# Will this change to a Trainium2 kernel pass its check?

The kernel runs 3 model parts in a row (persimmon, moonl, qwen317) on the 8 cores of one Trainium2 chip. It is written with Tile and Bass and kept as a source tree under src/, which a build step joins into one file. The check builds it, runs it in the instruction-level simulator with the race detector on, and compares the outputs with a reference. The source before the change passes.

## The change

~~~diff
--- a/src/common/places.py
+++ b/src/common/places.py
@@ -6,7 +6,7 @@
     "ident": _const(0, 256), "mask": _const(256, 256), "ones": _const(512, 256), "pick": _const(768, 32),
     "first_rows": _const(8096, 4096),
     "vec": _const(800, 480), "eps": (32 / 1024, 1280 / 1024, 1312 / 1024), "own16": _const(1344, 32), "own": _const(1376, 192),
-    "source": _const(9248, 96), "vec_rows": _const(1632, 256), "vec_raw": _const(1888, 32), "vec_down": _const(1920, 64), "same32": _const(9344, 256), "pick_i": _const(2848, 1152),
+    "source": _const(9248, 96), "vec_rows": _const(1632, 256), "vec_raw": _const(1888, 32), "vec_down": _const(1920, 64), "pick_i": _const(2848, 1152),
     "stats": (160 / 1024, *((2144 + 160 * i) / 1024 for i in range(4))),
     "rows": _const(4000, 4096),
     "x_own": _const(8096, 4096),
@@ -49,7 +49,7 @@
     "k_past": (4, A + 10, W + 106.5, W + 84, W + 110.5), "v_past": (16, W),
     "q_kT": (8, W + 16, A + 24), "q_w_qkv": (16, W + 60), "q_w_o": (8, W + 76),
     "q_x_own": (0.75, A + 9.25), "q_mine": (1 / 32, A + 9), "q_xT_own": (0.375, W + 119), "q_xT": _const(4000, 3072), "q_yT": (0.375, W + 119.5),
-    "q_sqT": (3, W + 121), "q_h": (1, W + 31), "q_hi": (1, W + 32), "q_lo": (1, W + 33), "q_part": (1, W + 35), "q_arrived": (8, W + 36), "q_y2": (1, W + 44), "q_one": (0.125, W + 45),
+    "q_sqT": (3, W + 121), "q_h": (4, W + 31), "q_part": (1, W + 35), "q_arrived": (8, W + 36), "q_y2": (1, W + 44), "q_one": (0.125, W + 45),
     "q_qk": (1, W + 45.125), "q_u": (1, W + 46.125), "q_t": (1, W + 28), "q_sq2": (1, W + 29), "q_qkv": (0.75, W + 30),
     "q_qm": (1, A + 10), "q_p": (1, A + 11), "q_pT": (1, A + 12), "q_dot": (0.5, A + 13), "q_fresh": (0.0625, A + 13.5),
     "q_mix": (0.1875, A + 13.625),
--- a/src/qwen317/attention.py
+++ b/src/qwen317/attention.py
@@ -30,7 +30,7 @@
     nc.vector.tensor_scalar(plan.fresh[:], plan.own_row[:], one[:, 16:17], one[:, 18:19], ALU.mult, ALU.mult)
 def mix(ctx, plan):
     nc = ctx.nc
-    ring, pT = Banks(ctx, "q_pT", [4, 1]), ctx.tile("q_pT", [P, c.ST, c.ROWS], BF)
+    ring, pT = Banks(ctx, "q_pT", [4, 0]), ctx.tile("q_pT", [P, c.ST, c.ROWS], BF)
     for k, on in ((0, "act"), (2, "dve")):
         ps = ring.next([P, 2, c.ROWS], BF)
         for a in range(2):
--- a/src/qwen317/heads.py
+++ b/src/qwen317/heads.py
@@ -3,18 +3,9 @@
 from src.common.types import ACT, ALU, BF, F32
 from src.qwen317 import config as c
 def project(ctx, plan):
-    plan.four = Banks(ctx, "q_qkv", [5]).next([c.ROWS, 4 * c.HEAD], F32)
+    ps = Banks(ctx, "q_qkv", [5]).next([c.ROWS, 4, c.HEAD], F32)
     for k in range(c.KT):
-        g = k % c.GROUPS
-        ctx.nc.tensor.matmul(plan.four[32 * g : 32 * g + 32, :], plan.h[:, k, :], plan.w_qkv[:, k, :], start=k < c.GROUPS,
-                             stop=k >= c.KT - c.GROUPS)
-def add_groups(ctx, plan):
-    nc, hi, lo = ctx.nc, *(ctx.tile(name, [c.ROWS, 4 * c.HEAD], BF) for name in ("q_hi", "q_lo"))
-    nc.scalar.copy(hi[:], plan.four[:])
-    nc.vector.tensor_tensor(lo[:], plan.four[:], hi[:], ALU.subtract)
-    ps = Banks(ctx, "q_qkv", [7]).next([c.ROWS, 4, c.HEAD], F32)
-    for n, half in enumerate((hi, lo)):
-        nc.tensor.matmul(ps[:].rearrange("p a c -> p (a c)"), plan.same[:], half[:], start=n == 0, stop=n == 1)
+        ctx.nc.tensor.matmul(ps[:], plan.h[:, k, :], plan.w_qkv[:, k, :], start=k == 0, stop=k == c.KT - 1)
     return ps
 def norm_and_turn(ctx, plan, ps):
     nc, one = ctx.nc, plan.one
--- a/src/qwen317/loads.py
+++ b/src/qwen317/loads.py
@@ -15,9 +15,11 @@
     ctx.stream.rows(plan.w_o, ctx.ins["qwen317_w_o"], order="(k p) c -> p k c")
 def cache(ctx, name):
     return ctx.ins[f"qwen317_{name}_past"].rearrange("b h (p s) e -> p b (h s) e", s=c.ST)
-def values(ctx, plan):
-    plan.v_past = ctx.tile("v_past", [P, c.BATCH, c.ST, c.HEAD], BF)
-    ctx.stream.load(plan.v_past, *((plan.v_past[:, b : b + 8], cache(ctx, "v")[:, b : b + 8]) for b in (0, 8)))
+def values(ctx, plan, half):
+    if half == 0:
+        plan.v_past = ctx.tile("v_past", [P, c.BATCH, c.ST, c.HEAD], BF)
+    some = slice(8 * half, 8 * half + 8)
+    ctx.stream.load(plan.v_past, (plan.v_past[:, some], cache(ctx, "v")[:, some]))
 def keys(ctx, quarter):
     k_past = ctx.tile("k_past", [P, 4, c.ST, c.HEAD], BF)
     ctx.stream.load(k_past, (k_past[:], cache(ctx, "k")[:, 4 * quarter : 4 * quarter + 4]))
@@ -48,10 +50,6 @@
     by_four = plan.own_row[:].rearrange("p (d e f) -> p d e f", d=2, f=4)
     for n in range(c.GROUPS):
         where(by_four[:, :, :, n], [[-16, 2], [-4, 4]], -33 * n, 1, ALU.not_equal, 1.0)
-    plan.same = ctx.tile("same32", [P, P], BF)
-    g.memset(plan.same[:], 0.0)
-    for n in range(1 - c.GROUPS, c.GROUPS):
-        where(plan.same[:], [[-1, P]], 32 * n, 1, ALU.not_equal, 1.0)
     g.memset(plan.head[:], 0.0)
     for n in range(c.ROWS // 16):
         block = ctx.tile("head_block", [P, 1], F32)
--- a/src/qwen317/take.py
+++ b/src/qwen317/take.py
@@ -27,12 +27,12 @@
     for r in range(CORES):
         nc.tensor.matmul(ps[:], ctx.const.ident[:], plan.xT[:, r, :], start=r == 0, stop=r == CORES - 1)
     y = ctx.tile("q_yT", [P, n], BF)
-    plan.h, plan.squares = ctx.tile("q_h", [P, c.KT, c.PAIR], BF), ctx.tile("q_sqT", [P, BLOCKS, c.ROWS], BF)
+    plan.h, plan.squares = ctx.tile("q_h", [P, c.KT, c.ROWS], BF), ctx.tile("q_sqT", [P, BLOCKS, c.ROWS], BF)
     by_block, times = (lambda tile: tile[:].rearrange("p (k b) -> p k b", b=c.BATCH)), c.ROWS // c.BATCH
     for k in range(c.KT):
         if k == 4:
             nc.vector.tensor_copy(y[:], ps[:])
-        values = by_block(ps if k < 4 else y)[:, k % BLOCKS, :].unsqueeze(1).broadcast_to([P, c.HEADS_A_KEY, c.BATCH])
+        values = by_block(ps if k < 4 else y)[:, k % BLOCKS, :].unsqueeze(1).broadcast_to([P, times, c.BATCH])
         nc.vector.tensor_scalar_mul(plan.h[:, k, :].rearrange("p (r b) -> p r b", b=c.BATCH), values, ctx.const.col("qwen317_g_a", k))
     nc.scalar.activation(plan.squares[:].rearrange("p k (r b) -> p k r b", b=c.BATCH),
                          by_block(y).unsqueeze(2).broadcast_to([P, BLOCKS, times, c.BATCH]), ACT.Square)
--- a/src/schedule.py
+++ b/src/schedule.py
@@ -90,8 +90,7 @@
     output.store(plan.hg_arrived)
     ctx.stage()
     q_loads.weights(ctx, after, "kv")
-    q_loads.values(ctx, after)
-    q_loads.output(ctx, after)
+    q_loads.values(ctx, after, 0)
     m_up.run(ctx, plan)
     ctx.stage()
 def moonl_ends_and_qwen(ctx, before, plan):
@@ -99,13 +98,16 @@
     m_down.begin(ctx, before)
     with ctx.tc.manual_schedule(engines=ENGINES):
         take.part(ctx, plan, before.hid_last, before.w_down)
+        ctx.stream.hold(plan.arrived)
+        q_loads.values(ctx, plan, 1)
+        q_loads.output(ctx, plan)
         out.prepare(ctx, plan)
         m_down.tile(ctx, before, 0)
         m_down.tile(ctx, before, 1)
         take.total(ctx, plan)
-        q_heads.project(ctx, plan)
+        ps = q_heads.project(ctx, plan)
         take.norm(ctx, plan)
-        q_heads.norm_and_turn(ctx, plan, q_heads.add_groups(ctx, plan))
+        q_heads.norm_and_turn(ctx, plan, ps)
         m_down.send(ctx, before, "m_down", (0, 1), ctx.trigger)
         m_down.tile(ctx, before, 4)
         m_down.send(ctx, before, "m_down_2", (4,))
@@ -118,8 +120,9 @@
         q_attention.softmax(ctx, plan, s)
         m_down.tile(ctx, before, 3, ("act",))
         m_down.send(ctx, before, "m_down_3", (2, 3))
-        m_down.collect(ctx, before, (4,))()
+        add = m_down.collect(ctx, before, (4,))
         q_attention.mix(ctx, plan)
+        add()
         out.begin(ctx, plan, before.y)
         out.send(ctx, plan, before.y)
         m_down.collect(ctx, before, (2, 3))()
~~~

## Review

The change alters memory places, the q_pT bank list, the projection groups, the value loads and the order in src/schedule.py. What order of stages, loads and engine work does src/schedule.py set before the change?

~~~text
$ cat -n src/schedule.py | sed -n '60,139p'
60	        latent.squares(ctx, plan, a)
61	    if a == latent.CHUNKS - 1:
62	        latent.norm(ctx, plan)
63	def moonl(ctx, plan, after, finish_before):
64	    latent.turn_own(ctx, plan)
65	    latent.project(ctx, plan)
66	    with ctx.tc.manual_schedule(engines={mybir.EngineType.PE}):
67	        query.run(ctx, plan, lambda: latent.turn_all(ctx, plan))
68	        finish_before()
69	    output = exchange.Publish(ctx, "0", 0, plan.y0, [(0, p.TILES)])
70	    output.send()
71	    ctx.stream.hold(plan.lat_arrived)
72	    keys = [q_loads.keys(ctx, quarter) for quarter in range(4)]
73	    m_loads.gate_up(ctx, plan)
74	    m_loads.down(ctx, plan)
75	    q_loads.weights(ctx, after, "q")
76	    m_attention.run(ctx, plan)
77	    m_attention.lift(ctx, plan)
78	    ctx.stage()
79	    m_oproj.run(ctx, plan)
80	    ctx.stage()
81	    ring = Banks(ctx, "kT", [2, 3])
82	    for quarter in range(4):
83	        q_loads.turn_keys(ctx, after, quarter, keys[quarter], ring)
84	        if quarter == 0:
85	            m_oproj.residual(ctx, plan)
86	    ctx.stage()
87	    take.prepare(ctx, after, plan.x3_hi, plan.x3_lo)
88	    ctx.stage()
89	    ctx.stream.hold(plan.hg_arrived)
90	    output.store(plan.hg_arrived)
91	    ctx.stage()
92	    q_loads.weights(ctx, after, "kv")
93	    q_loads.values(ctx, after)
94	    q_loads.output(ctx, after)
95	    m_up.run(ctx, plan)
96	    ctx.stage()
97	def moonl_ends_and_qwen(ctx, before, plan):
98	    ctx.const.log_and_exp(ctx)
99	    m_down.begin(ctx, before)
100	    with ctx.tc.manual_schedule(engines=ENGINES):
101	        take.part(ctx, plan, before.hid_last, before.w_down)
102	        out.prepare(ctx, plan)
103	        m_down.tile(ctx, before, 0)
104	        m_down.tile(ctx, before, 1)
105	        take.total(ctx, plan)
106	        q_heads.project(ctx, plan)
107	        take.norm(ctx, plan)
108	        q_heads.norm_and_turn(ctx, plan, q_heads.add_groups(ctx, plan))
109	        m_down.send(ctx, before, "m_down", (0, 1), ctx.trigger)
110	        m_down.tile(ctx, before, 4)
111	        m_down.send(ctx, before, "m_down_2", (4,))
112	        q_attention.queries(ctx, plan)
113	        m_down.collect(ctx, before, (0, 1))()
114	        exchange.publish(ctx, "1_a", 1, before.y, [(0, 2)])
115	        ctx.stage()
116	        m_down.tile(ctx, before, 2, ("act",))
117	        s = q_attention.scores(ctx, plan)
118	        q_attention.softmax(ctx, plan, s)
119	        m_down.tile(ctx, before, 3, ("act",))
120	        m_down.send(ctx, before, "m_down_3", (2, 3))
121	        m_down.collect(ctx, before, (4,))()
122	        q_attention.mix(ctx, plan)
123	        out.begin(ctx, plan, before.y)
124	        out.send(ctx, plan, before.y)
125	        m_down.collect(ctx, before, (2, 3))()
126	        exchange.publish(ctx, "1_b", 1, before.y, [(2, 4)], direct=True)
127	        warm.pe(ctx, 4, before.w_down[:, 0, :512], 2)
128	        out.store(ctx, plan)
129	def run(ctx):
130	    first, second = Persimmon(), Moonl()
131	    finish, third = persimmon(ctx, first, second)
132	    moonl(ctx, second, third, finish)
133	    moonl_ends_and_qwen(ctx, second, third)
~~~

The order was shown: before the change v_past and w_o load at lines 93 and 94, ahead of m_up.run; the change moves half of v_past and w_o behind stream.hold. The diff of places.py has the old q_h at W + 31 for 1 KB and q_part at W + 35, so the 4 KB q_h would end exactly where q_part begins. How does heads.py use h, w_qkv and banks 5 and 7?

~~~text
$ cat -n src/qwen317/heads.py | sed -n '1,60p'
1	from src.common import norms
2	from src.common.arena import Banks
3	from src.common.types import ACT, ALU, BF, F32
4	from src.qwen317 import config as c
5	def project(ctx, plan):
6	    plan.four = Banks(ctx, "q_qkv", [5]).next([c.ROWS, 4 * c.HEAD], F32)
7	    for k in range(c.KT):
8	        g = k % c.GROUPS
9	        ctx.nc.tensor.matmul(plan.four[32 * g : 32 * g + 32, :], plan.h[:, k, :], plan.w_qkv[:, k, :], start=k < c.GROUPS,
10	                             stop=k >= c.KT - c.GROUPS)
11	def add_groups(ctx, plan):
12	    nc, hi, lo = ctx.nc, *(ctx.tile(name, [c.ROWS, 4 * c.HEAD], BF) for name in ("q_hi", "q_lo"))
13	    nc.scalar.copy(hi[:], plan.four[:])
14	    nc.vector.tensor_tensor(lo[:], plan.four[:], hi[:], ALU.subtract)
15	    ps = Banks(ctx, "q_qkv", [7]).next([c.ROWS, 4, c.HEAD], F32)
16	    for n, half in enumerate((hi, lo)):
17	        nc.tensor.matmul(ps[:].rearrange("p a c -> p (a c)"), plan.same[:], half[:], start=n == 0, stop=n == 1)
18	    return ps
19	def norm_and_turn(ctx, plan, ps):
20	    nc, one = ctx.nc, plan.one
21	    qk, u, t, sq = (ctx.tile(name, [c.ROWS, 2, c.HEAD], F32) for name in ("q_qk", "q_u", "q_t", "q_sq2"))
22	    plan.qkv = ctx.tile("q_qkv", [c.ROWS, 3, c.HEAD], BF)
23	    nc.vector.tensor_scalar_mul(u[:, 0, :], ps[:, 1, :], plan.head[:, 1:2])
24	    nc.vector.scalar_tensor_tensor(qk[:, 0, :], ps[:, 0, :], plan.head[:, 0:1], u[:, 0, :], ALU.mult, ALU.add)
25	    nc.scalar.copy(qk[:, 1, :], ps[:, 2, :])
26	    for n in range(2):
27	        nc.scalar.activation(sq[:, n, :], qk[:, n, :], ACT.Square, scale=c.HEAD**-0.5, accum_out=one[:, 4 + n : 5 + n])
28	    norms.inverse_root(ctx, one[:, 6:8], one[:, 4:6], c.EPS, one[:, 1:2])
29	    nc.scalar.mul(plan.qkv[:, 2, :], ps[:, 3, :], one[:, 0:1])
30	    nc.vector.tensor_tensor(u[:], qk[:], plan.table[:, :, 0, :], ALU.mult)
31	    for lo, other in ((0, 64), (64, 0)):
32	        nc.vector.tensor_tensor(t[:, :, lo : lo + 64], qk[:, :, other : other + 64], plan.table[:, :, 1, lo : lo + 64], ALU.mult)
33	    nc.vector.tensor_tensor(u[:], u[:], t[:], ALU.add)
34	    for n in range(2):
35	        nc.vector.tensor_scalar(plan.qkv[:, n, :], u[:, n, :], one[:, 6 + n : 7 + n], one[:, 0:1], ALU.mult, ALU.mult)
~~~

The result showed project on bank 5 with groups of 32 rows and a sum in bank 7 via plan.same. The new code uses a three-dimensional output. How does take.py fill h, y and squares, and which banks does it take?

~~~text
$ cat -n src/qwen317/take.py | sed -n '1,70p'
1	from src.common import exchange
2	from src.common.arena import Banks
3	from src.common.types import ACT, ALU, BF, CORES, F32, P
4	from src.qwen317 import config as c
5	OWN = slice(64, 80)
6	BLOCKS = c.BEFORE // 128
7	def prepare(ctx, plan, hi, lo):
8	    nc, mine = ctx.nc, ctx.mem.bank("q_mine", [P, 1], F32, 1)
9	    nc.tensor.matmul(mine[:], ctx.const.ones[OWN, :], plan.source[OWN, 16:17], start=True, stop=True)
10	    factor, plan.residual = ctx.tile("q_mine", [P, 1], F32), ctx.tile("q_x_own", [P, BLOCKS, c.BATCH], F32)
11	    nc.vector.tensor_copy(factor[:], mine[:])
12	    nc.vector.tensor_tensor(plan.residual[:], hi[:, :, OWN], lo[:, :, OWN], ALU.add)
13	    nc.vector.tensor_scalar_mul(plan.residual[:], plan.residual[:], factor[:])
14	def part(ctx, plan, hid, w_down):
15	    nc = ctx.nc
16	    ps, count = Banks(ctx, "q_part", [1]).next([P, BLOCKS, c.BATCH], F32), hid.shape[1]
17	    for b in range(BLOCKS):
18	        cols = slice(128 * b, 128 * b + 128)
19	        for k in range(count):
20	            nc.tensor.matmul(ps[:, b, :], w_down[:, k, cols], hid[:, k, :], start=k == 0, stop=k == count - 1)
21	    own, plan.xT = ctx.tile("q_xT_own", [P, BLOCKS, c.BATCH], BF), ctx.tile("q_xT", [P, CORES, BLOCKS * c.BATCH], BF)
22	    nc.vector.scalar_tensor_tensor(own[:], ps[:], 0.5, plan.residual[:], ALU.mult, ALU.add)
23	    plan.arrived = exchange.gather(ctx, "take", plan.xT[:], own[:].rearrange("p k b -> p (k b)"))
24	def total(ctx, plan):
25	    nc, n = ctx.nc, BLOCKS * c.BATCH
26	    ps = Banks(ctx, "q_x", [4]).next([P, n], F32)
27	    for r in range(CORES):
28	        nc.tensor.matmul(ps[:], ctx.const.ident[:], plan.xT[:, r, :], start=r == 0, stop=r == CORES - 1)
29	    y = ctx.tile("q_yT", [P, n], BF)
30	    plan.h, plan.squares = ctx.tile("q_h", [P, c.KT, c.PAIR], BF), ctx.tile("q_sqT", [P, BLOCKS, c.ROWS], BF)
31	    by_block, times = (lambda tile: tile[:].rearrange("p (k b) -> p k b", b=c.BATCH)), c.ROWS // c.BATCH
32	    for k in range(c.KT):
33	        if k == 4:
34	            nc.vector.tensor_copy(y[:], ps[:])
35	        values = by_block(ps if k < 4 else y)[:, k % BLOCKS, :].unsqueeze(1).broadcast_to([P, c.HEADS_A_KEY, c.BATCH])
36	        nc.vector.tensor_scalar_mul(plan.h[:, k, :].rearrange("p (r b) -> p r b", b=c.BATCH), values, ctx.const.col("qwen317_g_a", k))
37	    nc.scalar.activation(plan.squares[:].rearrange("p k (r b) -> p k r b", b=c.BATCH),
38	                         by_block(y).unsqueeze(2).broadcast_to([P, BLOCKS, times, c.BATCH]), ACT.Square)
39	def norm(ctx, plan):
40	    nc, sums = ctx.nc, Banks(ctx, "q_ss", [6]).next([c.ROWS, 1], F32)
41	    one = plan.one = ctx.tile("q_one", [c.ROWS, 32], F32)
42	    for k in range(c.KT):
43	        nc.tensor.matmul(sums[:], plan.squares[:, k % BLOCKS, :], ctx.const.ones[:, 0:1], start=k == 0, stop=k == c.KT - 1)
44	    nc.scalar.activation(one[:, 2:3], sums[:], ACT.Ln, bias=ctx.const.eps[c.EPS][:], scale=1.0 / c.WIDTH)
45	    nc.scalar.activation(one[:, 0:1], one[:, 2:3], ACT.Exp, scale=-0.5)
46	    nc.scalar.activation(one[:, 1:2], one[:, 2:3], ACT.Exp, scale=-1.0)
~~~

The lines of take.py showed q_h written from bank 4 for k below 4. How does loads.py build values, output, keys and the head and own_row tables?

~~~text
$ cat -n src/qwen317/loads.py | sed -n '1,80p'
1	import concourse.bass as bass
2	from src.common import evac
3	from src.common.arena import Banks
4	from src.common.stream import small
5	from src.common.types import ALU, BF, F32, OWN, P
6	from src.qwen317 import config as c
7	def weights(ctx, plan, names):
8	    if names == "q":
9	        plan.w_qkv = ctx.tile("q_w_qkv", [P, c.KT, 512], BF)
10	    at = {"q": (0, 256), "k": (256, 384), "v": (384, 512)}
11	    ctx.stream.load(plan.w_qkv, *((plan.w_qkv[:, :, slice(*at[name])], ctx.ins[f"qwen317_w_{name}"].rearrange("(k p) c -> p k c", p=P))
12	                                  for name in names))
13	def output(ctx, plan):
14	    plan.w_o = ctx.tile("q_w_o", [P, c.HEADS_A_KEY, c.WIDTH], BF)
15	    ctx.stream.rows(plan.w_o, ctx.ins["qwen317_w_o"], order="(k p) c -> p k c")
16	def cache(ctx, name):
17	    return ctx.ins[f"qwen317_{name}_past"].rearrange("b h (p s) e -> p b (h s) e", s=c.ST)
18	def values(ctx, plan):
19	    plan.v_past = ctx.tile("v_past", [P, c.BATCH, c.ST, c.HEAD], BF)
20	    ctx.stream.load(plan.v_past, *((plan.v_past[:, b : b + 8], cache(ctx, "v")[:, b : b + 8]) for b in (0, 8)))
21	def keys(ctx, quarter):
22	    k_past = ctx.tile("k_past", [P, 4, c.ST, c.HEAD], BF)
23	    ctx.stream.load(k_past, (k_past[:], cache(ctx, "k")[:, 4 * quarter : 4 * quarter + 4]))
24	    return k_past
25	def turn_keys(ctx, plan, quarter, k_past, ring):
26	    if quarter == 0:
27	        plan.kT = [ctx.tile("q_kT", [P, 8, c.PAST], BF) for _ in range(2)]
28	    for b in range(0, 4, 2):
29	        ps = ring.next([P, 2, c.PAST], BF)
30	        for a in range(2):
31	            for s in range(c.ST):
32	                ctx.nc.tensor.transpose(ps[:, a, 128 * s : 128 * s + 128], k_past[:, b + a, s, :], ctx.const.ident[:])
33	        at = 4 * (quarter % 2) + b
34	        evac.copy(ctx, plan.kT[quarter // 2][:, at : at + 2, :], ps[:])
35	def masks(ctx, plan):
36	    g = ctx.nc.gpsimd
37	    plan.of_batch, plan.source = ctx.tile("of_batch", [P, c.BATCH, c.PAIR], BF), ctx.tile("source", [P, 3 * OWN], BF)
38	    plan.own_row, plan.head = ctx.tile("own_row", [P, c.PAIR], BF), ctx.tile("head", [P, 2], F32)
39	    def where(tile, pattern, base, row, op=ALU.is_equal, fill=0.0):
40	        g.affine_select(tile, tile, pattern=pattern, compare_op=op, fill=fill, base=base, channel_multiplier=row)
41	    g.memset(plan.of_batch[:], 1.0)
42	    for d in range(c.HEADS_A_KEY):
43	        where(plan.of_batch[:, :, 16 * d : 16 * d + 16], [[1, 16], [-1, 16]], 0, 0)
44	    g.memset(plan.source[:], 0.0)
45	    pid, rows = ctx.nc.sync.partition_id(), slice(OWN * c.SOURCE, OWN * c.SOURCE + OWN)
46	    small(ctx, plan.source[64:80, OWN : 2 * OWN], ctx.const.ident[rows, bass.ds(pid * OWN, OWN)], "sync")
47	    g.memset(plan.own_row[:], 0.0)
48	    by_four = plan.own_row[:].rearrange("p (d e f) -> p d e f", d=2, f=4)
49	    for n in range(c.GROUPS):
50	        where(by_four[:, :, :, n], [[-16, 2], [-4, 4]], -33 * n, 1, ALU.not_equal, 1.0)
51	    plan.same = ctx.tile("same32", [P, P], BF)
52	    g.memset(plan.same[:], 0.0)
53	    for n in range(1 - c.GROUPS, c.GROUPS):
54	        where(plan.same[:], [[-1, P]], 32 * n, 1, ALU.not_equal, 1.0)
55	    g.memset(plan.head[:], 0.0)
56	    for n in range(c.ROWS // 16):
57	        block = ctx.tile("head_block", [P, 1], F32)
58	        g.memset(block[:], 1.0)
59	        where(block[:], [[0, 1]], -16 * n, 1, ALU.is_ge)
60	        where(block[:], [[0, 1]], 16 * n + 15, -1, ALU.is_ge)
61	        g.tensor_tensor(plan.head[:, n % 2 : n % 2 + 1], plan.head[:, n % 2 : n % 2 + 1], block[:], ALU.add)
62	def tables(ctx, plan):
63	    nc = ctx.nc
64	    plan.table = ctx.tile("q_table", [c.ROWS, 2, 2, c.HEAD], F32)
65	    raw = ctx.tile("q_raw", [c.ROWS, 4, c.HEAD], BF)
66	    for n, name in enumerate(("cos", "sin")):
67	        for half in range(2):
68	            small(ctx, raw[:, n, 64 * half : 64 * half + 64], ctx.ins[f"qwen317_{name}"].broadcast_to([c.ROWS, 64]), "gpsimd")
69	    for n, name in enumerate(("g_qn", "g_kn")):
70	        small(ctx, raw[:, 2 + n, :], ctx.ins[f"qwen317_{name}"].unsqueeze(0).broadcast_to([c.ROWS, c.HEAD]), "gpsimd")
71	    for n, factor in enumerate((c.SCALE, 1.0)):
72	        nc.vector.scalar_tensor_tensor(plan.table[:, n, 0, :], raw[:, 0, :], factor, raw[:, 2 + n, :], ALU.mult, ALU.mult)
73	        for half in range(2):
74	            lo, other = 64 * half, 64 - 64 * half
75	            nc.vector.scalar_tensor_tensor(plan.table[:, n, 1, lo : lo + 64], raw[:, 1, lo : lo + 64], factor * (2 * half - 1),
76	                                           raw[:, 2 + n, other : other + 64], ALU.mult, ALU.mult)
~~~

loads.py shows v_past and w_o loaded through ctx.stream. How do hold, load and rows of stream.py bind the transfers to a queue and to a wait?

~~~text
$ cat -n src/common/stream.py | sed -n '1,40p'
1	from concourse import mybir
2	from src.common.types import P
3	RING = 10
4	_SYNC = mybir.DependencyInfo(mybir.DependencyClass.Sync, mybir.DependencyReason.DATA)
5	class Stream:
6	    def __init__(self, ctx):
7	        self.ctx, self.behind, self.count = ctx, None, 0
8	        self.ring = [ctx.tc.alloc_semaphore(f"stream_{n}") for n in range(RING)]
9	    def hold(self, wait):
10	        self.behind = wait
11	    def load(self, tile, *pieces):
12	        tc, sem = self.ctx.tc, self.ring[self.count % RING]
13	        self.count += 1
14	        with tc.tile_critical(name=f"load_{self.count}", done={(sem, 16 * len(pieces)): [tile]}) as section:
15	            for out, in_ in pieces:
16	                self.ctx.nc.sync.dma_start(out=out, in_=in_).then_inc(sem, 16)
17	        if self.behind is not None:
18	            tc.add_manual_dep(section, self.behind.ins.name, _SYNC, reason="the exchange has the DMA engines")
19	    def rows(self, tile, weight, step=None, order="(p k) c -> p k c", view=None):
20	        source, view = weight.rearrange(order, p=P), tile if view is None else view
21	        count = source.shape[1]
22	        step = step or count
23	        self.load(tile, *((view[:, k : k + step, :], source[:, k : k + step, :]) for k in range(0, count, step)))
24	def small(ctx, out, in_, queue="scalar"):
25	    return getattr(ctx.nc, queue).dma_start(out=out, in_=in_)
~~~

stream.py binds each load to semaphore count modulo 10 with done set to 16 for each piece, on the sync queue, behind the held wait. The change turns one v_past load into two and so moves w_o one slot on. The second bank of the ring of mix moves from bank 1 to bank 0 in the change. In which order do scores, softmax and mix read and write banks 4, 5 and 0 or 1?

~~~text
$ cat -n src/qwen317/attention.py | sed -n '1,60p'
1	from src.common import evac
2	from src.common.arena import Banks
3	from src.common.types import ACT, ALU, AX, BF, F32, P
4	from src.qwen317 import config as c
5	def queries(ctx, plan):
6	    nc, one = ctx.nc, plan.one
7	    ps = Banks(ctx, "q_qT", [5]).next([P, c.ROWS], BF)
8	    nc.tensor.transpose(ps[:], plan.qkv[:, 0, :], ctx.const.ident[:])
9	    plan.qm, dot = ctx.tile("q_qm", [P, c.BATCH, c.PAIR], BF), ctx.tile("q_dot", [c.ROWS, c.HEAD], F32)
10	    nc.vector.tensor_tensor(plan.qm[:], ps[:, : c.PAIR].unsqueeze(1).broadcast_to([P, c.BATCH, c.PAIR]), plan.of_batch[:], ALU.mult)
11	    nc.vector.tensor_tensor(dot[:], plan.qkv[:, 0, :], plan.qkv[:, 1, :], ALU.mult)
12	    nc.vector.reduce_sum(one[:, 12:13], dot[:], axis=AX.X)
13	def scores(ctx, plan):
14	    s = Banks(ctx, "q_s", [4]).next([c.ROWS, c.PAST], F32)
15	    for b in range(c.BATCH):
16	        g = b % c.GROUPS
17	        ctx.nc.tensor.matmul(s[32 * g : 32 * g + 32, :], plan.qm[:, b, :], plan.kT[b // 8][:, b % 8, :], start=b < c.GROUPS,
18	                             stop=b >= c.BATCH - c.GROUPS)
19	    return s
20	def softmax(ctx, plan, s):
21	    nc, one = ctx.nc, plan.one
22	    plan.p, plan.fresh = ctx.tile("q_p", [c.ROWS, c.PAST], BF), ctx.tile("q_fresh", [c.ROWS, c.PAIR], BF)
23	    nc.vector.reduce_max(one[:, 13:14], s[:], axis=AX.X)
24	    nc.vector.tensor_scalar(one[:, 14:15], one[:, 13:14], one[:, 12:13], -1.0, ALU.max, ALU.mult)
25	    nc.scalar.activation(plan.p[:], s[:], ACT.Exp, bias=one[:, 14:15], scale=1.0, accum_out=one[:, 15:16])
26	    nc.scalar.activation(one[:, 16:17], one[:, 12:13], ACT.Exp, bias=one[:, 14:15], scale=1.0)
27	    nc.vector.tensor_tensor(one[:, 17:18], one[:, 15:16], one[:, 16:17], ALU.add)
28	    nc.vector.reciprocal(one[:, 18:19], one[:, 17:18])
29	    nc.vector.tensor_scalar_mul(plan.p[:], plan.p[:], one[:, 18:19])
30	    nc.vector.tensor_scalar(plan.fresh[:], plan.own_row[:], one[:, 16:17], one[:, 18:19], ALU.mult, ALU.mult)
31	def mix(ctx, plan):
32	    nc = ctx.nc
33	    ring, pT = Banks(ctx, "q_pT", [4, 1]), ctx.tile("q_pT", [P, c.ST, c.ROWS], BF)
34	    for k, on in ((0, "act"), (2, "dve")):
35	        ps = ring.next([P, 2, c.ROWS], BF)
36	        for a in range(2):
37	            nc.tensor.transpose(ps[:, a, :], plan.p[:, 128 * (k + a) : 128 * (k + a) + 128], ctx.const.ident[:])
38	        evac.copy(ctx, pT[:, k : k + 2, :], ps[:], on=on)
39	    out = Banks(ctx, "q_mix", [5]).next([P, 2, c.BATCH], F32)
40	    nc.tensor.matmul(out[:].rearrange("p d b -> p (d b)"), plan.qkv[:, 2, :], plan.fresh[:], start=True, stop=False)
41	    by_head = pT[:].rearrange("p k (g d b) -> p k g d b", g=c.GROUPS, d=2)
42	    for ks in ((0, 1), (2, 3)):
43	        for b in range(c.BATCH):
44	            for k in ks:
45	                nc.tensor.matmul(out[:, :, b], plan.v_past[:, b, k, :], by_head[:, k, b % c.GROUPS, :, b], start=False,
46	                                 stop=b == c.BATCH - 1 and k == c.ST - 1)
47	    plan.mix = ctx.tile("q_mix", [P, 5 * c.BATCH], BF)
48	    nc.gpsimd.memset(plan.mix[:], 0.0)
49	    evac.copy(ctx, plan.mix[:, 16:80].rearrange("p (d z b) -> p d z b", d=2, b=c.BATCH)[:, :, 0, :], out[:], on="act")
~~~

The printed order of src/schedule.py interleaves m_down tiles with the Qwen steps. Which banks and tiles do tile, send and collect of m_down use, and what waits do they set?

~~~text
$ cat -n src/moonl/down.py | sed -n '1,70p'
1	from src.common import order, sums
2	from src.common.arena import Banks
3	from src.common.exchange import Exchange
4	from src.common.pipeline import Pipeline
5	from src.common.types import ALU, BF, F32, OWN, P
6	from src.moonl import config as c
7	def begin(ctx, plan):
8	    plan.arrived = {i: ctx.tile("m_arrived", [P, c.WIDTH], BF) for i in range(c.TILES)}
9	    plan.y, plan.parts = ctx.tile("m_y1", [c.MY_TOKENS, c.WIDTH], BF), {}
10	    plan.pipe, plan.ring, plan.sums = Pipeline(ctx, "m_down"), Banks(ctx, "m_down", (0, 2, 3)), Banks(ctx, "m_sum", [6, 7, 1])
11	def tile(ctx, plan, i, engines=("act", "dve")):
12	    nc, part = ctx.nc, ctx.tile("m_part", [P, c.WIDTH], BF)
13	    banks = [plan.ring.next([P, 512], F32) for _ in range(c.WIDTH // 512)]
14	    with plan.pipe.section() as s:
15	        for a, y in enumerate(banks):
16	            cols = slice(512 * a, 512 * a + 512)
17	            for k in range(c.HT):
18	                last = nc.tensor.matmul(y[:], plan.hid[:, k, i].rearrange("p r j -> p (r j)"), plan.w_down[:, k, cols],
19	                                        start=k == 0, stop=k == c.HT - 1)
20	            engine = engines[(a + i) % len(engines)]
21	            s.wait(engine, "full", s.add("full", last))
22	            s.add(engine, nc.scalar.mul(part[:, cols], y[:], 0.5) if engine == "act" else nc.vector.tensor_scalar_mul(part[:, cols], y[:], 0.5))
23	        s.finish([plan.hid, plan.w_down], "full")
24	        s.finish([part, *banks], "act", "dve")
25	    plan.parts[i] = part
26	def send(ctx, plan, stream, tiles, behind=None):
27	    with Exchange(ctx, [plan.arrived[i][:] for i in tiles], stream) as ex:
28	        for i in tiles:
29	            ex.scatter(plan.arrived[i][:], plan.parts[i][:], "R (S j) f -> S (R j) f", j=OWN)
30	            if behind is not None:
31	                order.behind(ctx, ex.trigger, behind, "the decode layer's rows go first")
32	def collect(ctx, plan, tiles):
33	    n, lo, hi = c.MY_TOKENS, 32 * (OWN * min(tiles) // 32), OWN * (max(tiles) + 1)
34	    ys = [plan.sums.next([n, 512], F32) for _ in range(c.WIDTH // 512)]
35	    for a, y in enumerate(ys):
36	        sums.groups(ctx, y, lambda i: plan.arrived[i][:, 512 * a : 512 * a + 512], tiles, False)
37	    def add():
38	        for a, y in enumerate(ys):
39	            cols = slice(512 * a, 512 * a + 512)
40	            ctx.nc.vector.tensor_tensor(plan.y[lo:hi, cols], y[lo:hi, :], plan.x3[lo:hi, cols], ALU.add)
41	    return add
~~~

down.py takes banks 0, 2 and 3 for m_down and 6, 7 and 1 for m_sum; collect already takes its banks before mix. What engines does ENGINES contain, and who else could read what the change deletes?

~~~text
$ grep -rnE '^ENGINES|ENGINES =|stream\.|^BANK|BANK =|same32|q_kT|q_hi|q_lo|plan\.four' src
src/qwen317/loads.py:11:    ctx.stream.load(plan.w_qkv, *((plan.w_qkv[:, :, slice(*at[name])], ctx.ins[f"qwen317_w_{name}"].rearrange("(k p) c -> p k c", p=P))
src/qwen317/loads.py:15:    ctx.stream.rows(plan.w_o, ctx.ins["qwen317_w_o"], order="(k p) c -> p k c")
src/qwen317/loads.py:20:    ctx.stream.load(plan.v_past, *((plan.v_past[:, b : b + 8], cache(ctx, "v")[:, b : b + 8]) for b in (0, 8)))
src/qwen317/loads.py:23:    ctx.stream.load(k_past, (k_past[:], cache(ctx, "k")[:, 4 * quarter : 4 * quarter + 4]))
src/qwen317/loads.py:27:        plan.kT = [ctx.tile("q_kT", [P, 8, c.PAST], BF) for _ in range(2)]
src/qwen317/loads.py:51:    plan.same = ctx.tile("same32", [P, P], BF)
src/qwen317/heads.py:6:    plan.four = Banks(ctx, "q_qkv", [5]).next([c.ROWS, 4 * c.HEAD], F32)
src/qwen317/heads.py:9:        ctx.nc.tensor.matmul(plan.four[32 * g : 32 * g + 32, :], plan.h[:, k, :], plan.w_qkv[:, k, :], start=k < c.GROUPS,
src/qwen317/heads.py:12:    nc, hi, lo = ctx.nc, *(ctx.tile(name, [c.ROWS, 4 * c.HEAD], BF) for name in ("q_hi", "q_lo"))
src/qwen317/heads.py:13:    nc.scalar.copy(hi[:], plan.four[:])
src/qwen317/heads.py:14:    nc.vector.tensor_tensor(lo[:], plan.four[:], hi[:], ALU.subtract)
src/moonl/loads.py:10:    ctx.stream.rows(plan.w_kv, ctx.ins["moonl_w_kv"])
src/moonl/loads.py:11:    ctx.stream.rows(plan.w_q, ctx.ins["moonl_w_q"], 4, view=plan.w_q.rearrange("p k h e -> p k (h e)"))
src/moonl/loads.py:14:    ctx.stream.rows(plan.w_lift, ctx.ins["moonl_w_lift"], order="(k p) c -> p k c", view=plan.w_lift.rearrange("p k h e -> p k (h e)"))
src/moonl/loads.py:17:    ctx.stream.rows(tile, ctx.ins["moonl_w_o"][:, 512 * a : 512 * a + 512], order="(k p) c -> p k c")
src/moonl/loads.py:21:    ctx.stream.load(plan.w_gu, *((plan.w_gu[:, n], ctx.ins[f"moonl_w_{name}"].rearrange("(k p) c -> p k c", p=P))
src/moonl/loads.py:25:    ctx.stream.rows(plan.w_down, ctx.ins["moonl_w_down"], order="(k p) c -> p k c")
src/schedule.py:18:from src.qwen317 import loads as q_loads
src/schedule.py:40:    ctx.stream.hold(plan.hg_arrived)
src/schedule.py:46:    q_loads.masks(ctx, later := Qwen())
src/schedule.py:47:    q_loads.tables(ctx, later)
src/schedule.py:53:        ctx.stream.hold(before.sent[a])
src/schedule.py:71:    ctx.stream.hold(plan.lat_arrived)
src/schedule.py:72:    keys = [q_loads.keys(ctx, quarter) for quarter in range(4)]
src/schedule.py:75:    q_loads.weights(ctx, after, "q")
src/schedule.py:83:        q_loads.turn_keys(ctx, after, quarter, keys[quarter], ring)
src/schedule.py:89:    ctx.stream.hold(plan.hg_arrived)
src/schedule.py:92:    q_loads.weights(ctx, after, "kv")
src/schedule.py:93:    q_loads.values(ctx, after)
src/schedule.py:94:    q_loads.output(ctx, after)
src/common/warm.py:3:BANK = 7
src/common/arena.py:4:BANK = 2 * KB
src/common/places.py:9:    "source": _const(9248, 96), "vec_rows": _const(1632, 256), "vec_raw": _const(1888, 32), "vec_down": _const(1920, 64), "same32": _const(9344, 256), "pick_i": _const(2848, 1152),
src/common/places.py:50:    "q_kT": (8, W + 16, A + 24), "q_w_qkv": (16, W + 60), "q_w_o": (8, W + 76),
src/common/places.py:52:    "q_sqT": (3, W + 121), "q_h": (1, W + 31), "q_hi": (1, W + 32), "q_lo": (1, W + 33), "q_part": (1, W + 35), "q_arrived": (8, W + 36), "q_y2": (1, W + 44), "q_one": (0.125, W + 45),
src/common/types.py:7:ENGINES = {mybir.EngineType.PE, mybir.EngineType.Activation, mybir.EngineType.DVE}
src/persimmon/loads.py:10:            ctx.stream.load(tile, (tile[:], ctx.ins["persimmon_x"][128 * i : 128 * i + 128, width * n : width * n + width]))
src/persimmon/loads.py:27:            ctx.stream.load(w, *((w[:, a], ctx.ins[f"persimmon_w_{name}"].rearrange("(p k) c -> p k c", p=P)[:, step * n : step * n + step, :])
src/persimmon/loads.py:39:        ctx.stream.rows(tile, ctx.ins[weight][:, width * a : width * a + width], order=order)
src/persimmon/oproj.py:6:BANKS = c.KT // STEP
~~~

ENGINES holds PE, Activation and DVE, so SP order is left to the scheduler. The changed project gives matmul a [128, 4, 128] output and a [128, 512] operand. Which matmuls in src/ write an output of other rank than the moving operand?

~~~text
$ grep -rnE 'matmul\(' src
src/qwen317/attention.py:17:        ctx.nc.tensor.matmul(s[32 * g : 32 * g + 32, :], plan.qm[:, b, :], plan.kT[b // 8][:, b % 8, :], start=b < c.GROUPS,
src/qwen317/attention.py:40:    nc.tensor.matmul(out[:].rearrange("p d b -> p (d b)"), plan.qkv[:, 2, :], plan.fresh[:], start=True, stop=False)
src/qwen317/attention.py:45:                nc.tensor.matmul(out[:, :, b], plan.v_past[:, b, k, :], by_head[:, k, b % c.GROUPS, :, b], start=False,
src/qwen317/take.py:9:    nc.tensor.matmul(mine[:], ctx.const.ones[OWN, :], plan.source[OWN, 16:17], start=True, stop=True)
src/qwen317/take.py:20:            nc.tensor.matmul(ps[:, b, :], w_down[:, k, cols], hid[:, k, :], start=k == 0, stop=k == count - 1)
src/qwen317/take.py:28:        nc.tensor.matmul(ps[:], ctx.const.ident[:], plan.xT[:, r, :], start=r == 0, stop=r == CORES - 1)
src/qwen317/take.py:43:        nc.tensor.matmul(sums[:], plan.squares[:, k % BLOCKS, :], ctx.const.ones[:, 0:1], start=k == 0, stop=k == c.KT - 1)
src/qwen317/heads.py:9:        ctx.nc.tensor.matmul(plan.four[32 * g : 32 * g + 32, :], plan.h[:, k, :], plan.w_qkv[:, k, :], start=k < c.GROUPS,
src/qwen317/heads.py:17:        nc.tensor.matmul(ps[:].rearrange("p a c -> p (a c)"), plan.same[:], half[:], start=n == 0, stop=n == 1)
src/qwen317/out.py:16:        ctx.nc.tensor.matmul(plan.part_ps[32 * a : 32 * a + 32, :], plan.source[OWN, window], y1[OWN, lo : lo + HALF],
src/qwen317/out.py:23:            nc.tensor.matmul(ps[32 * a : 32 * a + 32, :], plan.mix[:, at : at + 32], plan.w_o[:, d, lo : lo + HALF],
src/qwen317/out.py:32:        nc.tensor.matmul(y[:], ctx.const.ident[:], plan.parts[:, r, :] if r else plan.part[:], start=r == 0, stop=r == CORES - 1)
src/moonl/latent.py:27:        nc.tensor.matmul(ps[:], plan.h[:, k, :], plan.w_kv[:, k, :], start=k == 0, stop=k == c.KT - 1)
src/moonl/down.py:18:                last = nc.tensor.matmul(y[:], plan.hid[:, k, i].rearrange("p r j -> p (r j)"), plan.w_down[:, k, cols],
src/moonl/query.py:12:                nc.tensor.matmul(ps[:, h, :], plan.w_q[:, k, lo + h, : c.NOPE], plan.h[:, k, :], start=k == 0, stop=k == c.KT - 1)
src/moonl/query.py:20:            nc.tensor.matmul(ps[:], plan.h[:, k, :], plan.w_q[:, k, lo:hi, c.NOPE :], start=k == 0, stop=k == c.KT - 1)
src/moonl/query.py:38:                nc.tensor.matmul(ps[:, a, :], plan.w_kT[:, h, 128 * k : 128 * k + 128], plan.qT[:, h, :], start=True, stop=True)
src/moonl/up.py:26:                        last = nc.tensor.matmul(y[:], plan.w_gu[:, part, k, 128 * m : 128 * m + 128], h4[:, 4 * half : 4 * half + 4, k - lo, :],
src/moonl/attention.py:14:            nc.tensor.matmul(s[:, a:b], plan.qL[:, k, i, par].rearrange("p a j -> p (a j)"), plan.latT[:, k, a:b],
src/moonl/attention.py:16:        nc.tensor.matmul(s[:, a:b], plan.rotT[lo : lo + 64, i].rearrange("p a j -> p (a j)"), plan.latT[lo : lo + 64, c.LT, a:b],
src/moonl/attention.py:18:    nc.tensor.matmul(s[:, n - 128 : n], plan.own[:].rearrange("p a j -> p (a j)"), ctx.const.mask[:], start=False, stop=True)
src/moonl/attention.py:28:            ctx.nc.tensor.matmul(out[:], plan.lat[:, t, 128 * k : 128 * k + 128], pT[:, t].rearrange("p a r -> p (a r)"),
src/moonl/attention.py:70:                nc.tensor.matmul(ps[:, h - lo, :], plan.w_lift[:, k, h, 128:], plan.mixL[:, k, h % 2, h // 2, :],
src/moonl/oproj.py:13:        nc.tensor.matmul(y[:, a, :], plan.y0[:n, 128 * m : 128 * m + 128], ctx.const.ident[:n, :n], start=True, stop=False)
src/moonl/oproj.py:15:            nc.tensor.matmul(y[:, a, :], plan.w_o[m // 4][:, k, cols], plan.mixT[:, k, :], start=False, stop=k == c.KT - 1)
src/moonl/oproj.py:25:            nc.tensor.matmul(total[:], ctx.const.ones[:], sq[:, m, :], start=m == 0, stop=m == c.KT - 1)
src/moonl/oproj.py:55:                nc.tensor.matmul(rows[:, 128 * m : 128 * m + 128], half[:, 4 * a + m, :], ctx.const.ident[:], start=k == 0, stop=k == 1)
src/common/sums.py:8:        ctx.nc.tensor.matmul(y[rows, :], ctx.const.pick_i[:, i, rows], arrived(i), start=not begun and first[g] == i, stop=last[g] == i)
src/common/warm.py:7:        ctx.nc.tensor.matmul(ps[:], ctx.const.ident[:], values, start=True, stop=True)
src/persimmon/down.py:15:                last = nc.tensor.matmul(y[:], plan.hid[:, k, i].rearrange("p r j -> p (r j)"), plan.w_down[a][:, k, :],
src/persimmon/ln2.py:20:                nc.tensor.matmul(total[:], ctx.const.ones[:], values[:, m, :], start=m == 0, stop=m == c.KT - 1)
src/persimmon/ln2.py:60:                nc.tensor.matmul(rows[:, 128 * m : 128 * m + 128], half[:, 4 * a + m, :], ctx.const.ident[:], start=k == 0, stop=k == 1)
src/persimmon/up.py:27:                        last = nc.tensor.matmul(y[:], w, h4[:, 4 * half : 4 * half + 4, k - lo, :], start=k == 0, stop=k == c.KT - 1)
src/persimmon/attention.py:13:        nc.tensor.matmul(s[:, a:b], plan.qT[:, h, 128 * i : 128 * i + 128], plan.kT[:, h // 2, a:b], start=True, stop=b < n)
src/persimmon/attention.py:14:    nc.tensor.matmul(s[:, n - 128 : n], ctx.const.ident[:], ctx.const.mask[:], start=False, stop=True)
src/persimmon/attention.py:25:            ctx.nc.tensor.matmul(out[lo : lo + 64, :], plan.v[:, k, 64 * h : 64 * h + 64], pT[:, k, :], start=k == 0, stop=k == i)
src/persimmon/qkv.py:19:            self.ctx.nc.tensor.matmul(self.ps[32 * g : 32 * g + 32], self.plan.b_col[:, k, :], raw(self.plan, self.part, k),
src/persimmon/qkv.py:23:        self.ctx.nc.tensor.matmul(self.ps[0:32], self.ctx.const.ident[0:1, 0:32], self.plan.b_qkv[:, cols], start=False, stop=True)
src/persimmon/qkv.py:32:            self.ctx.nc.tensor.matmul((self.qk, self.v)[part][:], self.plan.h[:, k, tokens], self.plan.w_qkv[:, lo:hi, k, :],
src/persimmon/qkv.py:36:        self.ctx.nc.tensor.matmul((self.qk, self.v)[part][:], self.ctx.const.ones[:], self.plan.bias[:, lo:hi, :], start=False, stop=True)
(45 lines in all)
~~~

down.py line 24 lists the banks of each tile under act and dve, while tiles 2 and 3 use only act. What values does Pipeline.finish list, since mix now takes bank 0 right after tile 3?

~~~text
$ cat -n src/common/pipeline.py | sed -n '1,60p'
1	ENGINE = {"act": "scalar", "dve": "vector"}
2	class Pipeline:
3	    def __init__(self, ctx, name, counters=("full", "act", "dve")):
4	        self.ctx, self.name, self.sections = ctx, name, 0
5	        self.sem = {c: ctx.tc.alloc_semaphore(f"{name}_{c}") for c in counters}
6	    def section(self):
7	        self.sections += 1
8	        return Section(self)
9	class Section:
10	    def __init__(self, pipe):
11	        self.nc, self.sem, self.done = pipe.ctx.nc, pipe.sem, {}
12	        self.count = dict.fromkeys(pipe.sem, 0)
13	        self.guard = pipe.ctx.tc.tile_critical(name=f"{pipe.name}_{pipe.sections}", done=self.done)
14	    def __enter__(self):
15	        self.guard.__enter__()
16	        return self
17	    def __exit__(self, *error):
18	        return self.guard.__exit__(*error)
19	    def add(self, counter, instruction):
20	        instruction.then_inc(self.sem[counter], 1)
21	        self.count[counter] += 1
22	        return self.count[counter]
23	    def wait(self, engine, counter, count):
24	        if count > 0:
25	            getattr(self.nc, ENGINE.get(engine, engine)).wait_ge(self.sem[counter], count)
26	    def finish(self, tiles, *counters):
27	        for c in counters:
28	            if self.count[c]:
29	                self.done.setdefault((self.sem[c], self.count[c]), []).extend(tiles)
~~~

The pipeline skips counters with no increments. plan.arrived comes from exchange.gather in take.py line 23. Where in src/ are hg_arrived, lat_arrived and sent set, and do they come from the same kind of wait as plan.arrived?

~~~text
$ grep -rnE 'arrived\b|\.sent|class Plan|def stage|barrier' src
src/qwen317/plan.py:1:class Plan:
src/qwen317/take.py:23:    plan.arrived = exchange.gather(ctx, "take", plan.xT[:], own[:].rearrange("p k b -> p (k b)"))
src/qwen317/out.py:10:    plan.parts = ctx.tile("q_arrived", [P, CORES, HALF], BF)
src/moonl/latent.py:37:    plan.lat_arrived = exchange.gather(ctx, "latent", plan.lat[:], own[:], "R (i j) f -> S (R j) i f", j=OWN)
src/moonl/down.py:8:    plan.arrived = {i: ctx.tile("m_arrived", [P, c.WIDTH], BF) for i in range(c.TILES)}
src/moonl/down.py:27:    with Exchange(ctx, [plan.arrived[i][:] for i in tiles], stream) as ex:
src/moonl/down.py:29:            ex.scatter(plan.arrived[i][:], plan.parts[i][:], "R (S j) f -> S (R j) f", j=OWN)
src/moonl/down.py:36:        sums.groups(ctx, y, lambda i: plan.arrived[i][:, 512 * a : 512 * a + 512], tiles, False)
src/moonl/plan.py:1:class Plan:
src/moonl/oproj.py:47:        plan.hg, plan.hg_arrived = gather_chunks(ctx, "m_norm", "m_h3_all", own[:].rearrange("p k t -> p (k t)"), n, CHUNKS)
src/schedule.py:40:    ctx.stream.hold(plan.hg_arrived)
src/schedule.py:53:        ctx.stream.hold(before.sent[a])
src/schedule.py:71:    ctx.stream.hold(plan.lat_arrived)
src/schedule.py:89:    ctx.stream.hold(plan.hg_arrived)
src/schedule.py:90:    output.store(plan.hg_arrived)
src/common/sums.py:1:def groups(ctx, y, arrived, tiles, begun):
src/common/sums.py:8:        ctx.nc.tensor.matmul(y[rows, :], ctx.const.pick_i[:, i, rows], arrived(i), start=not begun and first[g] == i, stop=last[g] == i)
src/common/ctx.py:12:    def stage(self):
src/common/ctx.py:13:        self.tc.no_sync_barrier()
src/common/places.py:33:    "part": (6, A + 56, A + 32), "arrived": (6, *(A + 6 * a for a in range(4))),
src/common/places.py:46:    "m_part": (3, W + 103.5, W + 88.5, A + 55, A + 58, W + 91.5), "m_arrived": (3, A, A + 3, A + 6, A + 16, A + 19), "m_y1": (3, W + 116),
src/common/places.py:52:    "q_sqT": (3, W + 121), "q_h": (1, W + 31), "q_hi": (1, W + 32), "q_lo": (1, W + 33), "q_part": (1, W + 35), "q_arrived": (8, W + 36), "q_y2": (1, W + 44), "q_one": (0.125, W + 45),
src/common/exchange.py:10:        self.handle, self.sent = self.block.__enter__(), 0
src/common/exchange.py:15:        cc, sem = self.handle, self.handle.sems[self.sent]
src/common/exchange.py:16:        self.sent += 1
src/common/exchange.py:54:                cc.wait_entry_barrier(synchronizes=wholes)
src/persimmon/down.py:25:    sums.groups(ctx, y, lambda i: plan.arrived[a][:, i, :], range(c.TILES), False)
src/persimmon/down.py:28:    plan.sent, plan.arrived = [], [ctx.tile("arrived", [P, c.TILES, 512], BF) for _ in range(CHUNKS)]
src/persimmon/down.py:35:    with Exchange(ctx, [t[:] for t in plan.arrived], "down") as ex, ctx.tc.manual_schedule(engines=ENGINES):
src/persimmon/down.py:42:            plan.sent.append(ex.scatter(plan.arrived[a][:], part[:], "R (S j) i f -> S (R j) i f", j=OWN))
src/persimmon/ln2.py:52:        plan.hg, plan.hg_arrived = gather_chunks(ctx, "ln2", "h2_all", own[:].rearrange("p k t -> p (k t)"), n, CHUNKS)
src/persimmon/plan.py:1:class Plan:
~~~

lat_arrived comes from the same gather as plan.arrived. No matmul of rank mismatch is settled by the list, and the question of rank stays open for heads.py. Which F32 banks in src/ are allocated with three dimensions, as a whole-tile output of a matmul with a two-dimensional moving operand would show that mixed ranks are accepted?

~~~text
$ grep -rnE '(next|bank)\(.*\[[^],]+,[^],]+(,[^],]+)+\], F32|b_qkv = |w_qkv = |w_kv = |pT = ' src
src/qwen317/attention.py:33:    ring, pT = Banks(ctx, "q_pT", [4, 1]), ctx.tile("q_pT", [P, c.ST, c.ROWS], BF)
src/qwen317/attention.py:39:    out = Banks(ctx, "q_mix", [5]).next([P, 2, c.BATCH], F32)
src/qwen317/loads.py:9:        plan.w_qkv = ctx.tile("q_w_qkv", [P, c.KT, 512], BF)
src/qwen317/take.py:16:    ps, count = Banks(ctx, "q_part", [1]).next([P, BLOCKS, c.BATCH], F32), hid.shape[1]
src/qwen317/heads.py:15:    ps = Banks(ctx, "q_qkv", [7]).next([c.ROWS, 4, c.HEAD], F32)
src/moonl/query.py:9:        ps = ring.next([P, 6, n], F32)
src/moonl/query.py:18:        ps = ring.next([n, hi - lo, c.ROT], F32)
src/moonl/query.py:35:            ps = ring.next([P, c.PAIRS, n], F32)
src/moonl/up.py:11:    banks = [ring.next([P, 4, n], F32) for _ in range(RING)]
src/moonl/attention.py:10:    s = ring.next([c.ROWS, max(n, 512)], F32)
src/moonl/attention.py:26:        out = ps_m.next([P, 2, c.PAIRS, 16], F32)
src/moonl/attention.py:67:        ps = ring.next([P, 6, n], F32)
src/moonl/loads.py:8:    plan.w_kv = ctx.tile("m_w_kv", [P, c.KT, c.LAT + c.ROT], BF)
src/moonl/oproj.py:9:    nc, n, y = ctx.nc, c.MY_TOKENS, ctx.mem.bank("m_x3T", [P, STEP, c.MY_TOKENS], F32, 4 + b)
src/persimmon/up.py:11:    banks = [ring.next([P, 4, n], F32) for _ in range(RING)]
src/persimmon/attention.py:10:    s = ring.next([P, max(n, 512)], F32)
src/persimmon/attention.py:17:    ps, pT = ps_t.next([P, c.TILES, P], BF), ctx.tile("pT", [P, c.TILES, P], BF)
src/persimmon/loads.py:32:    plan.b_qkv = ctx.tile("b_qkv", [1, 3, c.MY_COLS], BF)
src/persimmon/qkv.py:15:        self.ps = ctx.mem.bank("bias", [P, self.hi - self.lo, c.MY_COLS], F32, bank)
src/persimmon/qkv.py:28:        self.qk, self.v = ps_qk.next([P, 2, c.MY_COLS], F32), ps_v.next([P, 1, c.MY_COLS], F32)
src/persimmon/heads.py:23:    nc, wide = ctx.nc, ctx.mem.bank("gains", [P, 2, c.HEAD], F32, bank)
src/persimmon/oproj.py:25:        n, y = c.MY_TOKENS, ring.next([P, STEP, c.MY_TOKENS], F32)
~~~

The grep answered the question of rank: moonl/attention.py line 26 allocates out as [P, 2, c.PAIRS, 16], and its line 28 writes out[:] from an operand rearranged to two dimensions. So mixed ranks are accepted in the passing source. What does the check report for the changed kernel?

## Verdict

1. q_h grows to 16 * 128 * 2 = 4096 bytes at W + 31, ending at W + 35, where q_part begins; q_arrived starts at W + 36 (places.py 52).
2. project sums in bank 5. Rows repeat the 16 batches, so the group sum and same32 are not needed; head (loads.py 55-61) selects per row as before. An output of higher rank than its moving operand has a precedent in moonl/attention.py 26 and 28.
3. q_pT takes bank 0, last used by m_down.tile 3. Its section lists the banks under the act count (down.py 24, pipeline.py 26-29), so Tile orders the transposes. Bank 1 still holds m_sum until add(), which now runs after mix but before out.begin reads rows 64 to 80 of y.
4. The second half of v_past and w_o wait for plan.arrived through a Sync dependency, as earlier loads do for lat_arrived and hg_arrived. SP is not in ENGINES (types.py 7), and take.part is written before the loads and does not read them. A cycle is unlikely; the take handshake was not opened.
5. The extra load shifts the semaphore ring. Both halves list v_past, as the q and kv loads list w_qkv.
6. The heaviest risk is step 4, with the SP order only partly read; it likely comes out clean.

Forecast: passes.

## The check

~~~text
tile_stack_persimmon_moonl_qwen317.py: 46 modules, 1832 lines
Relative error of output 0 in the simulator: 4.107e-03
Relative error of output 1 in the simulator: 5.480e-03
Relative error of output 2 in the simulator: 5.848e-03
1 passed
~~~

## What the pass rests on

The check passed with errors of 4.107e-03, 5.480e-03 and 5.848e-03 on the three outputs. The bank of the second q_pT buffer now matters, since add() reads bank 1 after mix. Do the docs say when a tile placed with an offset gives up its bytes to a later tile on the same offset?

~~~text
$ grep -rnE 'offset=N|offset=.*(release|overlap|wait)|release.*(overlap|last use|offset)|waiting for tile slot|Deadlock detected' docs/trainium-docs/programming-models/02-tile.md
(library or docs, not printed)
~~~

Line 48 of 02-tile.md answers: tiles placed by offset in a pool may overlap, and Tile adds waits that hold back the first write of a later one until whatever was written before in the same place has been used for the last time. Bank 1 holds the third m_sum tile of collect until add() reads it, and add() now stands behind mix. Does the build still order the kernel when the second q_pT bank is 1 again?

Bank 0 for the second q_pT tile lets add() stand behind mix. The third m_sum tile of collect(4) lies in bank 1 (down.py lines 10 and 34), and add() is its last reader. With bank 1, the PE transposes for k = 2 must wait for add(), while DVE, in written order, must first copy those transposes out (evac on dve). Each then waits for the other, so the build should stop on this cycle.

~~~diff
--- a/src/qwen317/attention.py
+++ b/src/qwen317/attention.py
@@ -30,7 +30,7 @@
     nc.vector.tensor_scalar(plan.fresh[:], plan.own_row[:], one[:, 16:17], one[:, 18:19], ALU.mult, ALU.mult)
 def mix(ctx, plan):
     nc = ctx.nc
-    ring, pT = Banks(ctx, "q_pT", [4, 0]), ctx.tile("q_pT", [P, c.ST, c.ROWS], BF)
+    ring, pT = Banks(ctx, "q_pT", [4, 1]), ctx.tile("q_pT", [P, c.ST, c.ROWS], BF)
     for k, on in ((0, "act"), (2, "dve")):
         ps = ring.next([P, 2, c.ROWS], BF)
         for a in range(2):
~~~

A deadlock at the build is likely: Tile's scheduler should find the q_pT transposes in bank 1 waiting for the m_sum tile's release, and add() held behind the DVE copy of those transposes.

~~~text
tile_stack_persimmon_moonl_qwen317.py: 46 modules, 1832 lines
E   concourse.bass_interp.DeadlockException: Deadlock detected!
E   Tile q_pT_5033 (needed by I-5034, InstMatmult from src/qwen317/attention.py:37) is waiting for a slot of tag 'q_pT_592' of pool 'banks' (bufs=1); live tiles on the bytes of that tag's free slots: m_sum_5024.
E   If tiles on the same bytes must be live at the same time, give one of them other bytes, for example with offset= or a larger ring window.
Core 0 deadlocked waiting for tile slot q_pT_5033 (space=PSUM, bytes=262144, tag=Some("q_pT_592_banks_98")) in I-5034
(cores stuck: [0]; every core's waits and its program are in check.log)
1 failed
~~~

## Why

In src/schedule.py the change moves add() for tile 4 behind q_attention.mix, and in src/qwen317/attention.py it moves the second q_pT tile from bank 1 to bank 0. The third m_sum tile of that collect lies in bank 1 (src/moonl/down.py), and add() reads it on DVE. With bank 1 restored and add() left behind mix, the build deadlocked: the transpose at attention.py:37 waited for a slot on whose bytes m_sum was live, while DVE's written order put the copy of q_pT ahead of add(). The runs do not isolate the later loads, the larger q_h or the new projection; these passed together. In these sources, q_pT on bank 1 held with add() ahead of mix, q_pT on bank 0 held with add() behind it, and q_pT on bank 1 with add() behind it deadlocked.

Read before the verdict: src/schedule.py:60-139, src/qwen317/heads.py:1-60, src/qwen317/take.py:1-70, src/qwen317/loads.py:1-80, src/common/stream.py:1-40, src/qwen317/attention.py:1-60, src/moonl/down.py:1-70, src/common/pipeline.py:1-60.
